# Will this change to a Trainium2 kernel pass its check?

The kernel runs 3 model parts in a row (whispe, codegen350, persimmon) on the 8 cores of one Trainium2 chip. It is written with Tile and Bass and kept as a source tree under src/, which a build step joins into one file. The check builds it, runs it in the instruction-level simulator with the race detector on, and compares the outputs with a reference. The source before the change passes.

## The change

~~~diff
--- a/src/codegen350/flow.py
+++ b/src/codegen350/flow.py
@@ -8,7 +8,7 @@
 from src.persimmon import enter as enter3
 from src.persimmon.merge import Merge
 from src.whispe import finish as finish1
-WEIGHTS = 15.0
+WEIGHTS = 22.0
 def run(kit):
     kit.arena.stage("codegen350.run")
     outs = finish1.buffers(kit) + buffers(kit) + enter3.buffers(kit)
@@ -21,17 +21,17 @@
     last, values = qkv.Turned(kit, attend.SHAPE, qkv.Q, (LAST,)), qkv.Values(kit, attend.SHAPE, qkv.V, (0, 1))
     out = keys.ops(0) + first.ops(1) + values.ops(4) + last.ops(6)
     def behind():
-        kit.stream.pump(8, gate=live.gate2)
+        kit.stream.pump(4, gate=live.gate2)
         finish1.send(kit, channel, live.gate2)
+        finish1.store(kit)
     out.append(Op(SP, 0.0, behind, out[:1]))
     one, zero = attend.block(kit, FIRST), attend.block(kit, LAST)
     out += one.ops(2, [values.last], keys.puts + first.puts)
     out += zero.ops(8, [values.last], keys.puts + last.puts)
     ups = [Up(kit, FIRST), Up(kit, LAST)]
-    out += ups[0].ops(10, 0.25, None, one.exps + zero.exps)
+    out += ups[0].ops(10, 0.1, None, one.exps + zero.exps)
     downs = [Down(kit, j, channel) for j in (FIRST, LAST)]
     out += downs[0].ops(11, 0.0, ups[0].gelus + [one.last])
-    out.append(Op(SP, 0.0, lambda: finish1.store(kit), [downs[0].sent]))
     out += ups[1].ops(20, 0.25, ups[0], ())
     enter = enter3.Enter(kit, channel)
     out += enter.ops(12, downs[0].sent)
--- a/src/persimmon/config.py
+++ b/src/persimmon/config.py
@@ -1,4 +1,4 @@
-from src.common.dims import AXES, P
+from src.common.dims import AXES, COLS, P
 from src.common.stream import Load
 IN = 2048
 HIDDEN = 1024
@@ -11,5 +11,5 @@
     down = ins["persimmon_w_down"].rearrange("(k p) c -> p k c", p=P)
     half = IN // P // 2
     out = [Load(f"persimmon.up{u}", "codegen350.run", [up[:, h + PAIR * u : h + PAIR * (u + 1), :] for h in (0, half)]) for u in range(half // PAIR)]
-    return out + [Load(f"persimmon.down{u}", "persimmon.down", [down[:, PAIR * u : PAIR * (u + 1), :]]) for u in range(HT // PAIR)]
+    return out + [Load(f"persimmon.down{n}", "persimmon.down", [down[:, :, n * COLS : (n + 1) * COLS]]) for n in range(IN // COLS)]
 
--- a/src/persimmon/down.py
+++ b/src/persimmon/down.py
@@ -1,15 +1,14 @@
 from src.common.dims import COLS, P
-from src.persimmon.config import HT, IN, PAIR
+from src.persimmon.config import HT
 BANKS = (4, 5, 6, 7)
 def run(kit, n, channel):
     nc, live = kit.nc, kit.live
     part = kit.sb("persimmon.part")
-    cols = slice(n * COLS, (n + 1) * COLS)
+    w = kit.stream.get(f"persimmon.down{n}").rearrange("p (k c) -> p k c", c=COLS)
     for t in range(2):
         ps = kit.ps("persimmon.down", BANKS, (P, COLS))
         for m in range(HT):
-            w = kit.stream.get(f"persimmon.down{m // PAIR}").rearrange("p (k c) -> p k c", c=IN)
-            nc.tensor.matmul(ps[:], lhsT=live.hid3[:, m, t * P : (t + 1) * P], rhs=w[:, m % PAIR, cols], start=m == 0, stop=m == HT - 1)
+            nc.tensor.matmul(ps[:], lhsT=live.hid3[:, m, t * P : (t + 1) * P], rhs=w[:, m, :], start=m == 0, stop=m == HT - 1)
         if t:
             nc.scalar.copy(part[:, t, :], ps[:])
         else:
--- a/src/persimmon/flow.py
+++ b/src/persimmon/flow.py
@@ -11,6 +11,8 @@
     with Channel(kit, outs, chunks + 3) as channel:
         for m in range(HT):
             up.run(kit, m)
+            if m == 0:
+                kit.stream.pump(chunks, gate=kit.live.gate3)
         finish2.run(kit, LAST)
         for n in range(2):
             finish2.keep(kit, LAST, n)
--- a/src/persimmon/up.py
+++ b/src/persimmon/up.py
@@ -6,7 +6,9 @@
         live.hid3 = kit.sb("persimmon.hid")
     ps = kit.ps("persimmon.up", BANKS, (P, BLOCK))
     for k in range(KT):
-        nc.tensor.matmul(ps[:], lhsT=live.w[:, k, m * P : (m + 1) * P], rhs=live.ng[:, :, k, :], start=k == 0, stop=k == KT - 1)
+        mm = nc.tensor.matmul(ps[:], lhsT=live.w[:, k, m * P : (m + 1) * P], rhs=live.ng[:, :, k, :], start=k == 0, stop=k == KT - 1)
+        if m == k == 0:
+            live.gate3 = mm
     r = kit.sb("persimmon.r")
     out = r[:].rearrange("p (t s i) -> p s t i", t=2, s=CORES, i=HALF)
     src = ps[:].rearrange("p (s t i) -> p s t i", s=CORES, t=2, i=HALF)
--- a/src/whispe/begin.py
+++ b/src/whispe/begin.py
@@ -3,7 +3,7 @@
 from src.common.planner import PE, Op
 from src.whispe import norm_a, out_proj, qkv
 from src.whispe.config import BLOCKS
-AHEAD = 13
+AHEAD = 9
 def loads(kit, first, rest):
     nc = kit.nc
     norm_a.load(kit)
@@ -17,7 +17,7 @@
     angles.load(kit, nc.sync)
     kit.stream.pump(2)
     out_proj.load(kit)
-    kit.stream.pump(AHEAD - 2)
+    kit.stream.pump(AHEAD - 4)
 def run(kit, first):
     softmax.prepare(kit, "whispe", kit.nc.vector.memset)
     ops = [Op(PE, 0.4, lambda: first.turn(0), ready=5.5)]
--- a/src/whispe/ffn.py
+++ b/src/whispe/ffn.py
@@ -1,6 +1,6 @@
 from src.common.dims import ACTF, COLS, KT, P, WIDTH
 from src.whispe.config import CHUNK, CHUNKS, ROWS
-UP, DOWN = (4, 5), (6, 7)
+UP, DOWN = (3, 4, 5), (6, 7)
 PER = CHUNK // P
 def up(kit, c):
     nc, live = kit.nc, kit.live
@@ -9,6 +9,7 @@
     for m in range(PER):
         for k in range(KT):
             nc.tensor.matmul(ps[:, m, :], lhsT=w[:, k, m * P : (m + 1) * P], rhs=live.h2[:, k, :], start=k == 0, stop=k == KT - 1)
+    for m in range(PER):
         nc.scalar.activation(hid[:, m, :], ps[:, m, :], ACTF.Gelu_apprx_tanh, bias=kit.vecs.col("whispe_b_up", c * PER + m))
     return hid
 def down(kit, c, hid):
--- a/src/whispe/flow.py
+++ b/src/whispe/flow.py
@@ -16,7 +16,7 @@
     out_proj.residual(kit)
     warm.matmuls(kit, 7, WAIT)
     out_proj.run(kit)
-    kit.stream.pump(3, gate=kit.live.gate1)
+    kit.stream.pump(9, gate=kit.live.gate1)
     out_proj.keep(kit)
 def mlp(kit):
     kit.arena.stage("whispe.ffn")
~~~

## Review

The diff moves weight prefetch: it changes the counts and gates of kit.stream.pump, AHEAD, the load list in src/persimmon/config.py, and the place of finish1.store. This look, from the name pump in the diff, asks where the stream is defined and where each pump, get, Load, gate and WEIGHTS use stands in src.

~~~text
$ grep -rnE 'pump\(|stream\.get|Load\(|gate[0-9]|WEIGHTS|AHEAD|class Stream|Stream\(' src
src/common/kit.py:8:        self.stream = Stream(self, loads)
src/common/stream.py:16:class Stream:
src/common/stream.py:28:    def pump(self, count, gate=None):
src/whispe/config.py:15:    out = [Load("whispe.qkv", "whispe.begin", [k_tiles("w_q"), k_tiles("w_k"), k_tiles("w_v")])]
src/whispe/config.py:17:    out += [Load(f"whispe.o{h}", "whispe.out", [w_o[:, h * KT // 2 : (h + 1) * KT // 2, :]]) for h in range(2)]
src/whispe/config.py:21:        out.append(Load(f"whispe.up{c}", "whispe.ffn", [up[:, :, c * CHUNK : (c + 1) * CHUNK]]))
src/whispe/config.py:22:        out.append(Load(f"whispe.down{c}", "whispe.ffn", [down[:, c * per : (c + 1) * per, :]]))
src/whispe/flow.py:19:    kit.stream.pump(3, gate=kit.live.gate1)
src/whispe/flow.py:26:        kit.stream.pump(3)
src/whispe/begin.py:6:AHEAD = 13
src/whispe/begin.py:11:    kit.stream.pump(1)
src/whispe/begin.py:14:    kit.stream.pump(2)
src/whispe/begin.py:18:    kit.stream.pump(2)
src/whispe/begin.py:20:    kit.stream.pump(AHEAD - 2)
src/whispe/ffn.py:7:    w = kit.stream.get(f"whispe.up{c}").rearrange("p (k c) -> p k c", c=CHUNK)
src/whispe/ffn.py:16:    w = kit.stream.get(f"whispe.down{c}").rearrange("p (k c) -> p k c", c=WIDTH)
src/whispe/out_proj.py:29:            w = kit.stream.get(f"whispe.o{k // (KT // 2)}").rearrange("p (k c) -> p k c", c=WIDTH)
src/whispe/out_proj.py:33:                live.gate1 = mm
src/whispe/qkv.py:11:        nc, h, w = self.kit.nc, self.kit.live.h, self.kit.stream.get("whispe.qkv")
src/persimmon/down.py:11:            w = kit.stream.get(f"persimmon.down{m // PAIR}").rearrange("p (k c) -> p k c", c=IN)
src/persimmon/config.py:13:    out = [Load(f"persimmon.up{u}", "codegen350.run", [up[:, h + PAIR * u : h + PAIR * (u + 1), :] for h in (0, half)]) for u in range(half // PAIR)]
src/persimmon/config.py:14:    return out + [Load(f"persimmon.down{u}", "persimmon.down", [down[:, PAIR * u : PAIR * (u + 1), :]]) for u in range(HT // PAIR)]
src/persimmon/merge.py:7:    slot = kit.stream.get(f"persimmon.up{k // PAIR}").rearrange("p (k c) -> p k c", c=HIDDEN)
src/codegen350/down.py:14:        w_o = kit.stream.get("codegen350.qkvo")[:, 3 * KT * P : 4 * KT * P]
src/codegen350/down.py:15:        down = kit.stream.get("codegen350.down").rearrange("p (k c) -> p k c", c=WIDTH)
src/codegen350/config.py:16:        Load("codegen350.qkvo", "codegen350.run", [k_tiles("w_q"), k_tiles("w_k"), k_tiles("w_v"), k_tiles("w_o")]),
src/codegen350/config.py:17:        Load("codegen350.up", "codegen350.run", [k_tiles("w_up")]),
src/codegen350/config.py:18:        Load("codegen350.down", "codegen350.run", [k_tiles("w_down")]),
src/codegen350/flow.py:11:WEIGHTS = 15.0
src/codegen350/flow.py:24:        kit.stream.pump(8, gate=live.gate2)
src/codegen350/flow.py:25:        finish1.send(kit, channel, live.gate2)
src/codegen350/flow.py:39:    out += Merge(kit).ops(18, WEIGHTS, [enter.sent])
src/codegen350/up.py:11:        w = kit.stream.get("codegen350.up").rearrange("p (k c) -> p k c", c=HIDDEN)
src/codegen350/qkv.py:12:        w, hg = self.kit.stream.get("codegen350.qkvo"), self.kit.live.hg
src/codegen350/qkv.py:19:                    self.kit.live.gate2 = mm
~~~

The result places Stream in src/common/stream.py, pump at line 28, with pumps in begin.py lines 11, 14, 18, 20, whispe/flow.py lines 19 and 26, and codegen350/flow.py line 24. This look, from the class line, asks how pump places a load in memory, what its gate orders, and how get resolves a name.

~~~text
$ cat -n src/common/stream.py | sed -n '1,60p'
1	from dataclasses import dataclass
2	from src.common.arena import Buf
3	from src.common.dims import BF16, P
4	from src.common.order import wait_for
5	SLOT = 4096
6	SLOTS = 16
7	SEMS = 12
8	TICKS = 16
9	@dataclass
10	class Load:
11	    name: str
12	    last: str
13	    views: list
14	def bufs(loads, first):
15	    return [Buf(f"ring{s}", (P, SLOT), BF16, first, loads[s::SLOTS][-1].last) for s in range(SLOTS)]
16	class Stream:
17	    def __init__(self, kit, loads):
18	        self.kit, self.slots, self.loads, self.next, self.ring = kit, {}, loads, 0, 0
19	        self.sems = [kit.tc.alloc_semaphore(f"stream{i}") for i in range(SEMS)]
20	    def fetch(self, tile, pairs, queue, gate=None):
21	        sem = self.sems[self.ring % SEMS]
22	        self.ring += 1
23	        with self.kit.tc.tile_critical(name="fetch", done={(sem, TICKS * len(pairs)): [tile[:]]}) as section:
24	            for out, view in pairs:
25	                queue.dma_start(out=out, in_=view).then_inc(sem, TICKS)
26	        if gate is not None:
27	            wait_for(self.kit, section, gate, "the exchange has the DMA engines")
28	    def pump(self, count, gate=None):
29	        for load in self.loads[self.next : self.next + count]:
30	            slot, at, pairs = self.kit.arena.take(f"ring{self.next % SLOTS}"), 0, []
31	            for view in load.views:
32	                n = 1
33	                for x in view.shape[1:]:
34	                    n *= x
35	                dst = slot[:, at : at + n]
36	                if len(view.shape) == 3:
37	                    dst = dst.rearrange("p (a b) -> p a b", a=view.shape[1])
38	                pairs.append((dst, view))
39	                at += n
40	            assert at <= SLOT, load.name
41	            self.fetch(slot, pairs, self.kit.nc.sync, gate)
42	            gate = None
43	            self.slots[load.name] = slot
44	            self.next += 1
45	    def get(self, name):
46	        return self.slots[name]
~~~

It showed 16 ring slots of 4096 columns and 12 semaphores: load i takes slot i modulo 16, its fetch takes semaphore ring modulo 12, and a gate holds the first load of a pump. Hazards: slot reuse before last read, semaphore reuse after 12 fetches, blocked sync queue. From the flow.py hunk: what surrounds the gate1 pump and the pump at line 26?

~~~text
$ cat -n src/whispe/flow.py | sed -n '1,50p'
1	from src.codegen350 import angles
2	from src.codegen350 import enter as enter2
3	from src.common import softmax, warm
4	from src.common.dims import ACTF
5	from src.common.exchange import Channel
6	from src.whispe import attend, ffn, out_proj
7	WAIT = 10
8	HANDOVER = 20
9	def attention(kit):
10	    kit.arena.stage("whispe.attend")
11	    with Channel(kit, attend.buffers(kit), len(attend.parts())) as channel:
12	        attend.run(kit, channel)
13	    kit.arena.stage("whispe.out")
14	    warm.table(kit, ACTF.Gelu_apprx_tanh)
15	    angles.run(kit, (4, 5))
16	    out_proj.residual(kit)
17	    warm.matmuls(kit, 7, WAIT)
18	    out_proj.run(kit)
19	    kit.stream.pump(3, gate=kit.live.gate1)
20	    out_proj.keep(kit)
21	def mlp(kit):
22	    kit.arena.stage("whispe.ffn")
23	    softmax.prepare(kit, "codegen350", kit.nc.gpsimd.memset)
24	    with Channel(kit, enter2.buffers(kit), 1) as channel:
25	        ffn.run(kit)
26	        kit.stream.pump(3)
27	        kit.arena.stage("codegen350.enter")
28	        enter2.run(kit, channel)
29	    warm.table(kit, ACTF.Exp)
30	    warm.matmuls(kit, 7, HANDOVER)
~~~

The stream lines show fetch as the taker of a stream semaphore through self.ring, but not whether anything else calls it. This look, from fetch and wait_for in src/common/stream.py, asks who else calls fetch, who calls wait_for, where arena.take and the tile helpers kit.sb and kit.ps are defined, and which constants size the loads.

~~~text
$ grep -rnE '\.fetch\(|wait_for|def (take|stage|sb|ps|wait_for)\b|tile_critical|alloc_semaphore|^(CHUNK|CHUNKS|PAIR|HT|COLS|KT|WIDTH|LAYERS|BLOCKS|HIDDEN|IN|P|ROWS|BANKS|UP)\b|bufs\(' src
src/schedule.py:14:    *consts.bufs(FIRST, LAST),
src/schedule.py:15:    *vecs.bufs("vecs1", FIRST, plan.FFN),
src/schedule.py:16:    *vecs.bufs("vecs2", FIRST, LAST),
src/schedule.py:26:        bufs = SHARED + stream.bufs(loads, FIRST) + plan.BUFS + plan2.BUFS + plan3.BUFS
src/common/kit.py:10:    def sb(self, name):
src/common/kit.py:12:    def ps(self, name, banks, shape, **kw):
src/common/arena.py:49:    def stage(self, name):
src/common/arena.py:52:    def take(self, name):
src/common/dims.py:2:P = 128
src/common/dims.py:8:WIDTH = 1024
src/common/dims.py:9:KT = WIDTH // P
src/common/dims.py:11:COLS = 512
src/common/vecs.py:3:def bufs(group, first, last):
src/common/vecs.py:18:        self.kit.stream.fetch(self.rows, pairs, queue)
src/common/stream.py:4:from src.common.order import wait_for
src/common/stream.py:14:def bufs(loads, first):
src/common/stream.py:19:        self.sems = [kit.tc.alloc_semaphore(f"stream{i}") for i in range(SEMS)]
src/common/stream.py:23:        with self.kit.tc.tile_critical(name="fetch", done={(sem, TICKS * len(pairs)): [tile[:]]}) as section:
src/common/stream.py:27:            wait_for(self.kit, section, gate, "the exchange has the DMA engines")
src/common/stream.py:41:            self.fetch(slot, pairs, self.kit.nc.sync, gate)
src/common/order.py:6:def wait_for(kit, later, earlier, reason):
src/common/consts.py:36:def bufs(first, last):
src/common/consts.py:44:        kit.stream.fetch(raw, [(raw[:], nc.inline_tensor(PARTS["eye"](), name="eye_table")[:, :])], nc.scalar)
src/common/consts.py:55:        kit.stream.fetch(raw, [(raw[:], table[:, :])], nc.sync)
src/common/exchange.py:2:from src.common.order import wait_for
src/common/exchange.py:17:            wait_for(self.kit, self.cc.last_trigger, gate, "the DMA engines are another exchange's")
src/common/softmax.py:3:ROWS = ((0, HEAD), (HEAD, P))
src/whispe/config.py:4:BLOCKS = TOKENS // BLOCK
src/whispe/config.py:5:ROWS = BLOCKS * OWN
src/whispe/config.py:7:HIDDEN = 4096
src/whispe/config.py:8:CHUNK = 512
src/whispe/config.py:9:CHUNKS = HIDDEN // CHUNK
src/whispe/norm_a.py:6:BANKS = ((4, 5), (6, 7))
src/whispe/norm_a.py:13:        kit.stream.fetch(tile, [(tile[:], x[t * P : (t + 1) * P, :])], nc.scalar if t % 2 else nc.sync)
src/whispe/begin.py:13:    kit.stream.fetch(b_v, [(b_v[:], kit.ins["whispe_b_v"][:].partition_broadcast(128))], nc.sync)
src/whispe/ffn.py:3:UP, DOWN = (4, 5), (6, 7)
src/whispe/out_proj.py:15:    kit.stream.fetch(live.xo, pairs + [(live.xo[ROWS : ROWS + 1, :], row("whispe_b_o"))], nc.sync)
src/whispe/out_proj.py:16:    kit.stream.fetch(live.hi, [(live.hi[ROWS : ROWS + 1, :], row("whispe_b_down"))], nc.sync)
src/whispe/out_proj.py:17:    kit.stream.fetch(live.y0, [(live.y0[ROWS : ROWS + 1, :], row("codegen350_b_down"))], nc.sync)
src/whispe/out_proj.py:18:    kit.stream.fetch(live.y1, [(live.y1[2 * OWN : 2 * OWN + 1, :], row("persimmon_b_down"))], nc.sync)
(55 lines in all)
~~~

whispe/flow.py shows gate1 taken after out_proj.run, the pump standing between run and keep, then the ffn inside a Channel; the grep showed fetches for consts, vecs, norm_a, begin and out_proj sharing the 12 semaphores. This look, from gate1 at out_proj.py line 33, asks which matmul is gate1, which banks out_proj holds and what keep does.

~~~text
$ cat -n src/whispe/out_proj.py | sed -n '1,60p'
1	import concourse.bass as bass
2	from src.common.dims import ALU, BLOCK, COLS, KT, OWN, WIDTH
3	from src.common.flip import flip_rows, gain_bias
4	from src.common.norms import Norm
5	from src.whispe.config import BLOCKS, ROWS
6	OUT, FLIP = (0, 1), (2, 3)
7	def load(kit):
8	    nc, live = kit.nc, kit.live
9	    live.xo, live.hi, live.lo = kit.sb("whispe.xo"), kit.sb("whispe.hi"), kit.sb("whispe.lo")
10	    live.y0, live.y1 = kit.sb("y0"), kit.sb("y1")
11	    nc.gpsimd.memset(live.y1[0:OWN, WIDTH:], 0.0)
12	    pid = nc.sync.partition_id()
13	    row = lambda name: kit.ins[name].rearrange("(o c) -> o c", o=1)
14	    pairs = [(live.xo[j * OWN : (j + 1) * OWN, :], kit.ins["whispe_x"][bass.ds(pid * OWN + j * BLOCK, OWN), :]) for j in range(BLOCKS)]
15	    kit.stream.fetch(live.xo, pairs + [(live.xo[ROWS : ROWS + 1, :], row("whispe_b_o"))], nc.sync)
16	    kit.stream.fetch(live.hi, [(live.hi[ROWS : ROWS + 1, :], row("whispe_b_down"))], nc.sync)
17	    kit.stream.fetch(live.y0, [(live.y0[ROWS : ROWS + 1, :], row("codegen350_b_down"))], nc.sync)
18	    kit.stream.fetch(live.y1, [(live.y1[2 * OWN : 2 * OWN + 1, :], row("persimmon_b_down"))], nc.sync)
19	def residual(kit):
20	    nc, live = kit.nc, kit.live
21	    live.out = [kit.ps("whispe.o", [b], (ROWS, COLS)) for b in OUT]
22	    for n, ps in enumerate(live.out):
23	        rhs = live.xo[: ROWS + 1, n * COLS : (n + 1) * COLS]
24	        nc.tensor.matmul(ps[:], lhsT=kit.consts.pick3[: ROWS + 1, :], rhs=rhs, start=True, stop=False, skip_group_check=True)
25	def run(kit):
26	    nc, live = kit.nc, kit.live
27	    for n, ps in enumerate(live.out):
28	        for k in range(KT):
29	            w = kit.stream.get(f"whispe.o{k // (KT // 2)}").rearrange("p (k c) -> p k c", c=WIDTH)
30	            rhs = w[:, k % (KT // 2), n * COLS : (n + 1) * COLS]
31	            mm = nc.tensor.matmul(ps[:], lhsT=live.mixed[:, k, :], rhs=rhs, start=False, stop=k == KT - 1, skip_group_check=True)
32	            if n == k == 0:
33	                live.gate1 = mm
34	    norm, n2 = Norm(kit, "whispe.lnm", 0, ROWS), kit.sb("whispe.n2")
35	    norm.stats([ps[:] for ps in live.out])
36	    norm.root()
37	    norm.center(n2[:, :COLS], live.out[0][:])
38	    norm.center_act(n2[:, COLS:], live.out[1][:])
39	    flipped = flip_rows(kit, "whispe.flip", FLIP, n2, 0, ROWS, kit.consts.eye)
40	    live.h2 = kit.sb("whispe.h2")
41	    gain_bias(kit, live.h2, flipped, "whispe_g_m", "whispe_b_m")
42	def keep(kit):
43	    nc, live = kit.nc, kit.live
44	    for n, ps in enumerate(live.out):
45	        cols = slice(n * COLS, (n + 1) * COLS)
46	        nc.scalar.copy(live.hi[:ROWS, cols], ps[:])
47	        nc.vector.tensor_tensor(live.lo[:, cols], ps[:], live.hi[:ROWS, cols], ALU.subtract)
~~~

gate1 is the first matmul of out_proj.run (lines 32-33), and out_proj holds banks 0 and 1 for live.out and 2 and 3 for the flip, so bank 3, which ffn UP gains, was lent to whispe.flip. This look, from class Channel in the flow.py lines, asks what the exchange waits for and what a gate orders against it.

~~~text
$ cat -n src/common/exchange.py | sed -n '1,60p'
1	from src.common.dims import GROUPS
2	from src.common.order import wait_for
3	class Channel:
4	    def __init__(self, kit, outs, sems, stream=None):
5	        self.kit = kit
6	        self.guard = kit.tc.collective(replica_groups=GROUPS, shared_outs=outs, sems=sems, stream=stream)
7	    def __enter__(self):
8	        self.cc = self.guard.__enter__()
9	        self.free = list(self.cc.sems)
10	        return self
11	    def __exit__(self, *args):
12	        return self.guard.__exit__(*args)
13	    def _send(self, dst, src, gate=None, **how):
14	        sem = self.free.pop(0)
15	        inc = self.cc.remote_dma_broadcast_einops(dst, src, remote_sem=sem, **how)
16	        if gate is not None:
17	            wait_for(self.kit, self.cc.last_trigger, gate, "the DMA engines are another exchange's")
18	        return self.cc.wait_inc(sem, inc, acquire=[dst])
19	    def gather(self, dst, src, pattern, gate=None):
20	        return self._send(dst, src, gate, repeat=pattern)
21	    def swap(self, dst, src, pattern):
22	        return self._send(dst, src, rearrange=pattern)
23	def gather(kit, dst, src, pattern, stream=None):
24	    with Channel(kit, [dst], 1, stream) as ch:
25	        return ch.gather(dst, src, pattern)
26	def swap(kit, dst, src, pattern, stream=None):
27	    with Channel(kit, [dst], 1, stream) as ch:
28	        return ch.swap(dst, src, pattern)
~~~

This look, from arena.take in stream.py line 30 and kit.sb and kit.ps in the grep, asks how arena.py places a buffer and when a slot or a PSUM bank is given again.

~~~text
$ cat -n src/common/arena.py | sed -n '1,80p'
1	from dataclasses import dataclass
2	from math import prod
3	from src.common.dims import BANK, BF16, F32
4	LIMIT = 204 * 1024
5	@dataclass(frozen=True)
6	class Buf:
7	    name: str
8	    shape: tuple
9	    dtype: object
10	    first: str
11	    last: str
12	    count: int = 1
13	    @property
14	    def bytes(self):
15	        size = prod(self.shape[1:]) * (2 if self.dtype is BF16 else 4)
16	        return -(-size // 32) * 32
17	def plan(bufs, stages):
18	    at = {s: i for i, s in enumerate(stages)}
19	    slots = [(b, i) for b in bufs for i in range(b.count)]
20	    slots.sort(key=lambda x: (-(at[x[0].last] - at[x[0].first] + 1) * x[0].bytes, x[0].name, x[1]))
21	    placed, out = [], {}
22	    for b, i in slots:
23	        lo, hi = at[b.first], at[b.last]
24	        assert lo <= hi, b
25	        taken = sorted((o, o + n) for o, n, l, h in placed if l <= hi and lo <= h)
26	        off = 0
27	        for s, e in taken:
28	            if off + b.bytes <= s:
29	                break
30	            off = max(off, e)
31	        placed.append((off, b.bytes, lo, hi))
32	        out[b.name, i] = off
33	    top = max(o + n for o, n, _, _ in placed)
34	    assert top <= LIMIT, f"the plan needs {top} bytes per partition"
35	    return out
36	class Arena:
37	    def __init__(self, tc, bufs, stages):
38	        self.bufs = {b.name: b for b in bufs}
39	        assert len(self.bufs) == len(bufs)
40	        self.offsets = plan(bufs, stages)
41	        self.at = {s: i for i, s in enumerate(stages)}
42	        self.now = 0
43	        self.turn = {}
44	        self.tc = tc
45	    def open(self, stack):
46	        self.sbuf = stack.enter_context(self.tc.sbuf_pool(name="arena", bufs=1))
47	        self.psum = stack.enter_context(self.tc.psum_pool(name="banks", bufs=1))
48	        return self
49	    def stage(self, name):
50	        assert self.at[name] >= self.now
51	        self.now = self.at[name]
52	    def take(self, name):
53	        b = self.bufs[name]
54	        assert self.at[b.first] <= self.now <= self.at[b.last], f"{name} is not planned for stage {self.now}"
55	        n = self.turn[name] = self.turn.get(name, -1) + 1
56	        return self.sbuf.tile(list(b.shape), b.dtype, name=f"{name}_{n}".replace(".", "_"), offset=self.offsets[name, n % b.count])
57	    def bank(self, name, index, shape, dtype=F32):
58	        n = self.turn[name] = self.turn.get(name, -1) + 1
59	        return self.psum.tile(list(shape), dtype, name=f"{name}_{n}".replace(".", "_"), offset=index * BANK)
60	    def turn_of(self, name, banks, shape, dtype=F32):
61	        n = self.turn.get(name, -1) + 1
62	        return self.bank(name, banks[n % len(banks)], shape, dtype)
~~~

exchange.py showed a gate holding only cc.last_trigger and wait_inc acquiring dst; arena.py showed tiles at fixed offsets over planned stages and banks at index times BANK. Open hazards: semaphore reuse, ring overwrite, bank 3, early store on SP, planner order. From the hunk in codegen350/flow.py: what stands around behind, store and the Up operations?

~~~text
$ cat -n src/codegen350/flow.py | sed -n '1,60p'
1	from src.codegen350 import attend, qkv
2	from src.codegen350.down import Down, buffers
3	from src.codegen350.flow_dims import FIRST, LAST
4	from src.codegen350.up import Up
5	from src.common import planner
6	from src.common.exchange import Channel
7	from src.common.planner import SP, Op
8	from src.persimmon import enter as enter3
9	from src.persimmon.merge import Merge
10	from src.whispe import finish as finish1
11	WEIGHTS = 15.0
12	def run(kit):
13	    kit.arena.stage("codegen350.run")
14	    outs = finish1.buffers(kit) + buffers(kit) + enter3.buffers(kit)
15	    with Channel(kit, outs, 4) as channel:
16	        planner.emit(ops(kit, channel), {**attend.SHAPE.pools()})
17	def ops(kit, channel):
18	    live = kit.live
19	    live.hid, live.mix = kit.sb("codegen350.hid"), kit.sb("codegen350.mix")
20	    keys, first = qkv.Turned(kit, attend.SHAPE, qkv.K, (0, 1)), qkv.Turned(kit, attend.SHAPE, qkv.Q, (FIRST,))
21	    last, values = qkv.Turned(kit, attend.SHAPE, qkv.Q, (LAST,)), qkv.Values(kit, attend.SHAPE, qkv.V, (0, 1))
22	    out = keys.ops(0) + first.ops(1) + values.ops(4) + last.ops(6)
23	    def behind():
24	        kit.stream.pump(8, gate=live.gate2)
25	        finish1.send(kit, channel, live.gate2)
26	    out.append(Op(SP, 0.0, behind, out[:1]))
27	    one, zero = attend.block(kit, FIRST), attend.block(kit, LAST)
28	    out += one.ops(2, [values.last], keys.puts + first.puts)
29	    out += zero.ops(8, [values.last], keys.puts + last.puts)
30	    ups = [Up(kit, FIRST), Up(kit, LAST)]
31	    out += ups[0].ops(10, 0.25, None, one.exps + zero.exps)
32	    downs = [Down(kit, j, channel) for j in (FIRST, LAST)]
33	    out += downs[0].ops(11, 0.0, ups[0].gelus + [one.last])
34	    out.append(Op(SP, 0.0, lambda: finish1.store(kit), [downs[0].sent]))
35	    out += ups[1].ops(20, 0.25, ups[0], ())
36	    enter = enter3.Enter(kit, channel)
37	    out += enter.ops(12, downs[0].sent)
38	    out += downs[1].ops(22, 0.25, ups[1].gelus + [zero.last, enter.sent])
39	    out += Merge(kit).ops(18, WEIGHTS, [enter.sent])
40	    return out
~~~

codegen350/flow.py showed behind at lines 23-26 doing pump and finish1.send on SP after out[:1], and store at line 34 formerly waiting on downs[0].sent. This look, from finish1 imported at line 10, asks what send and store do in finish.py, on which engine, and which whispe lines take PSUM banks or set the begin order.

~~~text
$ grep -rnE 'finish|sent|store|def (send|keep|buffers)|\.gather\(|\.swap\(|nc\.sync|kit\.ps\(|fetch\(|live\.y[01]|\.load\(|pump|gate|Buf\("(y0|y1|whispe\.(hid|up|ffn|rows|tail))' src/whispe
src/whispe/flow.py:19:    kit.stream.pump(3, gate=kit.live.gate1)
src/whispe/flow.py:26:        kit.stream.pump(3)
src/whispe/norm_a.py:13:        kit.stream.fetch(tile, [(tile[:], x[t * P : (t + 1) * P, :])], nc.scalar if t % 2 else nc.sync)
src/whispe/norm_a.py:45:            self.ps = [self.kit.ps("whispe.turn", [b], (P, 4, BLOCK), dtype=BF16) for b in BANKS[self.j % 2]]
src/whispe/plan.py:20:    Buf("whispe.rows", (P, 2, P), BF16, ATTEND, ATTEND, 2),
src/whispe/plan.py:30:    Buf("whispe.hid", (P, 4, ROWS), BF16, FFN, FFN, 3),
src/whispe/finish.py:5:    nc.scalar.copy(live.y0[:ROWS, :COLS], live.down[0][:])
src/whispe/finish.py:6:    nc.vector.tensor_copy(live.y0[:ROWS, COLS:], live.down[1][:])
src/whispe/finish.py:7:def buffers(kit):
src/whispe/finish.py:8:    kit.live.y0all = kit.sb("y0all")
src/whispe/finish.py:9:    return [kit.live.y0all[:]]
src/whispe/finish.py:10:def send(kit, channel, gate):
src/whispe/finish.py:11:    channel.gather(kit.live.y0all[:], kit.live.y0[:ROWS, :], "R p c -> S p R c", gate)
src/whispe/finish.py:12:def store(kit):
src/whispe/finish.py:16:        kit.nc.sync.dma_start(out=rows, in_=kit.live.y0all[j * OWN : (j + 1) * OWN, :, :])
src/whispe/begin.py:9:    norm_a.load(kit)
src/whispe/begin.py:10:    first.load(nc.sync)
src/whispe/begin.py:11:    kit.stream.pump(1)
src/whispe/begin.py:13:    kit.stream.fetch(b_v, [(b_v[:], kit.ins["whispe_b_v"][:].partition_broadcast(128))], nc.sync)
src/whispe/begin.py:14:    kit.stream.pump(2)
src/whispe/begin.py:16:    rest.load(nc.sync)
src/whispe/begin.py:17:    angles.load(kit, nc.sync)
src/whispe/begin.py:18:    kit.stream.pump(2)
src/whispe/begin.py:19:    out_proj.load(kit)
src/whispe/begin.py:20:    kit.stream.pump(AHEAD - 2)
src/whispe/ffn.py:8:    ps, hid = kit.ps("whispe.up", UP, (P, PER, ROWS)), kit.sb("whispe.hid")
src/whispe/ffn.py:24:    live.down = [kit.ps("whispe.down", [b], (ROWS, COLS)) for b in DOWN]
src/whispe/out_proj.py:10:    live.y0, live.y1 = kit.sb("y0"), kit.sb("y1")
src/whispe/out_proj.py:11:    nc.gpsimd.memset(live.y1[0:OWN, WIDTH:], 0.0)
src/whispe/out_proj.py:12:    pid = nc.sync.partition_id()
src/whispe/out_proj.py:15:    kit.stream.fetch(live.xo, pairs + [(live.xo[ROWS : ROWS + 1, :], row("whispe_b_o"))], nc.sync)
src/whispe/out_proj.py:16:    kit.stream.fetch(live.hi, [(live.hi[ROWS : ROWS + 1, :], row("whispe_b_down"))], nc.sync)
src/whispe/out_proj.py:17:    kit.stream.fetch(live.y0, [(live.y0[ROWS : ROWS + 1, :], row("codegen350_b_down"))], nc.sync)
src/whispe/out_proj.py:18:    kit.stream.fetch(live.y1, [(live.y1[2 * OWN : 2 * OWN + 1, :], row("persimmon_b_down"))], nc.sync)
src/whispe/out_proj.py:21:    live.out = [kit.ps("whispe.o", [b], (ROWS, COLS)) for b in OUT]
src/whispe/out_proj.py:33:                live.gate1 = mm
src/whispe/out_proj.py:42:def keep(kit):
src/whispe/attend.py:6:def buffers(kit):
src/whispe/attend.py:18:            channel.swap(kit.live.mixed[:, :, a:b], kit.live.mix[:, :, a:b], "R p S c -> S p R c")
src/whispe/qkv.py:13:        self.ps = self.kit.ps("whispe.proj", BANKS, (P, 2, HEAD) if self.i == V else (P, n))
~~~

finish.py lines 11-16 showed store as a sync DMA of y0all, the tile that send gathers, so it needs no down; begin.py gives 1+2+2+5 loads, flow.py 9 and 3. From chunks, gate3, cols and Merge in the diff: does src/persimmon use chunks as 4, leave a stale cols or IN, and use banks or engines that WEIGHTS moves?

~~~text
$ grep -rnE 'chunks|stage\(|\bcols\b|\bIN\b|HT\b|PAIR|BANKS|kit\.ps\(|Op\(|fetch\(|live\.(w|ng|hid3)\b|nc\.sync|import .*COLS' src/persimmon
src/persimmon/down.py:1:from src.common.dims import COLS, P
src/persimmon/down.py:2:from src.persimmon.config import HT, IN, PAIR
src/persimmon/down.py:3:BANKS = (4, 5, 6, 7)
src/persimmon/down.py:7:    cols = slice(n * COLS, (n + 1) * COLS)
src/persimmon/down.py:9:        ps = kit.ps("persimmon.down", BANKS, (P, COLS))
src/persimmon/down.py:10:        for m in range(HT):
src/persimmon/down.py:11:            w = kit.stream.get(f"persimmon.down{m // PAIR}").rearrange("p (k c) -> p k c", c=IN)
src/persimmon/down.py:12:            nc.tensor.matmul(ps[:], lhsT=live.hid3[:, m, t * P : (t + 1) * P], rhs=w[:, m % PAIR, cols], start=m == 0, stop=m == HT - 1)
src/persimmon/config.py:3:IN = 2048
src/persimmon/config.py:5:HT = HIDDEN // P
src/persimmon/config.py:8:PAIR = 2
src/persimmon/config.py:12:    half = IN // P // 2
src/persimmon/config.py:13:    out = [Load(f"persimmon.up{u}", "codegen350.run", [up[:, h + PAIR * u : h + PAIR * (u + 1), :] for h in (0, half)]) for u in range(half // PAIR)]
src/persimmon/config.py:14:    return out + [Load(f"persimmon.down{u}", "persimmon.down", [down[:, PAIR * u : PAIR * (u + 1), :]]) for u in range(HT // PAIR)]
src/persimmon/flow.py:3:from src.common.dims import COLS
src/persimmon/flow.py:6:from src.persimmon.config import HT, IN
src/persimmon/flow.py:8:    kit.arena.stage("persimmon.up")
src/persimmon/flow.py:9:    chunks = IN // COLS
src/persimmon/flow.py:11:    with Channel(kit, outs, chunks + 3) as channel:
src/persimmon/flow.py:12:        for m in range(HT):
src/persimmon/flow.py:18:        kit.arena.stage("persimmon.down")
src/persimmon/flow.py:19:        for n in range(chunks):
src/persimmon/flow.py:24:        finish.run(kit, chunks - 2)
src/persimmon/flow.py:25:        finish.store(kit, 0, chunks - 1, channel)
src/persimmon/flow.py:26:        finish.run(kit, chunks - 1)
src/persimmon/flow.py:27:        finish.store(kit, chunks - 1, chunks, channel)
src/persimmon/merge.py:3:from src.persimmon.config import HIDDEN, HT, PAIR
src/persimmon/merge.py:7:    slot = kit.stream.get(f"persimmon.up{k // PAIR}").rearrange("p (k c) -> p k c", c=HIDDEN)
src/persimmon/merge.py:8:    return slot[:, half * PAIR + k % PAIR, :]
src/persimmon/merge.py:12:        self.w = kit.live.w = kit.sb("persimmon.w")
src/persimmon/merge.py:21:            self.ps = self.kit.ps("persimmon.bias", [BANK], (P, HT))
src/persimmon/merge.py:31:            a = Op(ACT, act(HIDDEN), lambda k=k: self.scale(k), [], rank, 0.3, ready=ready + k)
src/persimmon/merge.py:32:            out += [a, Op(DVE, 1.35, lambda k=k: self.add(k), [a], rank, 0.3)]
src/persimmon/merge.py:33:        for m in range(HT):
src/persimmon/merge.py:34:            tens.append(Op(PE, 0.45, lambda m=m: self.products(m), list(needs) + tens[-1:], rank, 0.3, ready=ready + KT))
src/persimmon/merge.py:35:        return out + tens + [Op(DVE, 0.15, self.bias, list(tens), rank)]
src/persimmon/plan.py:2:from src.common.dims import BF16, BLOCK, COLS, CORES, F32, KT, OWN, P, WIDTH
src/persimmon/plan.py:3:from src.persimmon.config import HIDDEN, HT, IN
src/persimmon/plan.py:10:    Buf("persimmon.bias", (P, HT), F32, BEFORE, UP),
src/persimmon/plan.py:17:    Buf("persimmon.hid", (P, HT, BLOCK), BF16, UP, DOWN),
(67 lines in all)
~~~

persimmon/flow.py line 9 makes chunks 2048/512 = 4, so the gate3 pump takes the four down loads; the changed down.py, not config.py, drops cols. Merge takes bank BANK by persimmon.bias. From kit.ps and ffn UP in the diff: which bank numbers does each tile in src use, and who shares bank 3?

~~~text
$ grep -rnE '^[A-Z_, ]*(BANKS?|OUT|FLIP|UP|DOWN|PS|TURN)[A-Z_, ]* = |pools|\.ps\(|bank\(|turn_of\(|flip_rows\(|warm\.matmuls|angles\.run' src
src/common/flip.py:2:def flip_rows(kit, name, banks, x, lo, hi, eye):
src/common/flip.py:6:        ps = kit.ps(name, [b], (P, half, n), dtype=BF16)
src/common/warm.py:3:    ps = kit.ps("warm", [bank], (P, COLS))
src/common/kit.py:13:        return self.arena.turn_of(name, banks, shape, **kw)
src/common/arena.py:57:    def bank(self, name, index, shape, dtype=F32):
src/common/arena.py:60:    def turn_of(self, name, banks, shape, dtype=F32):
src/common/arena.py:62:        return self.bank(name, banks[n % len(banks)], shape, dtype)
src/common/dims.py:4:GROUPS = [list(range(CORES))]
src/common/dims.py:12:BANK = 2048
src/common/dims.py:13:EPS = 1e-05
src/common/vecs.py:21:        ps = self.kit.ps("vecs.turn", [bank], (P, P), dtype=BF16)
src/common/heads.py:6:STEPS = BLOCK // P
src/common/heads.py:24:    def pools(self):
src/common/heads.py:36:        ps = self.ps[c] = kit.ps(a.name + ".scores", a.scores, (P, COLS))
src/common/heads.py:51:        self.ps["row"] = self.kit.ps(self.a.name + ".row", [self.a.row], (P, BLOCK))
src/common/heads.py:59:        ps = self.ps["keys", pair] = kit.ps(a.name + ".keys", a.keys, (P, 2, BLOCK))
src/common/heads.py:98:        self.mixed, self.rows = self.kit.ps(self.a.name + ".mixed", [self.a.mixed], (P, STEPS, 2, PITCH)), self.kit.sb(self.a.name + ".rows")
src/common/heads.py:106:        self.turned = self.kit.ps(self.a.name + ".keys", self.a.keys, (P, STEPS, P), dtype=BF16)
src/common/planner.py:24:def order(ops, pools):
src/common/planner.py:34:        if op.pool and len(takes[op.pool]) >= pools[op.pool]:
src/common/planner.py:35:            last = freed_by[takes[op.pool][-pools[op.pool]]]
src/common/planner.py:51:def emit(ops, pools):
src/common/planner.py:52:    ordered, length = order(ops, pools)
src/whispe/flow.py:15:    angles.run(kit, (4, 5))
src/whispe/flow.py:17:    warm.matmuls(kit, 7, WAIT)
src/whispe/flow.py:30:    warm.matmuls(kit, 7, HANDOVER)
src/whispe/norm_a.py:6:BANKS = ((4, 5), (6, 7))
src/whispe/norm_a.py:45:            self.ps = [self.kit.ps("whispe.turn", [b], (P, 4, BLOCK), dtype=BF16) for b in BANKS[self.j % 2]]
src/whispe/plan.py:6:NORM, ATTEND, OUT, FFN = STAGES
src/whispe/ffn.py:3:UP, DOWN = (4, 5), (6, 7)
src/whispe/ffn.py:8:    ps, hid = kit.ps("whispe.up", UP, (P, PER, ROWS)), kit.sb("whispe.hid")
src/whispe/ffn.py:24:    live.down = [kit.ps("whispe.down", [b], (ROWS, COLS)) for b in DOWN]
src/whispe/out_proj.py:6:OUT, FLIP = (0, 1), (2, 3)
src/whispe/out_proj.py:21:    live.out = [kit.ps("whispe.o", [b], (ROWS, COLS)) for b in OUT]
src/whispe/out_proj.py:39:    flipped = flip_rows(kit, "whispe.flip", FLIP, n2, 0, ROWS, kit.consts.eye)
src/whispe/attend.py:19:    planner.emit(heads.work(kit, SHAPE, range(BLOCKS), put), SHAPE.pools())
src/whispe/qkv.py:4:BANKS = (0, 1, 2, 3)
src/whispe/qkv.py:13:        self.ps = self.kit.ps("whispe.proj", BANKS, (P, 2, HEAD) if self.i == V else (P, n))
src/persimmon/down.py:3:BANKS = (4, 5, 6, 7)
src/persimmon/down.py:9:        ps = kit.ps("persimmon.down", BANKS, (P, COLS))
(62 lines in all)
~~~

The list stopped at 40 of 62 lines: whispe.flip takes banks 2 and 3, ffn 3 to 7, but codegen350 banks were not shown, so Merge's bank stays open. The listing pointed to order and emit in planner.py. From WEIGHTS and Op in the diff: can a ready time or rate break a dependency or a pool order?

~~~text
$ cat -n src/common/planner.py | sed -n '1,70p'
1	from collections import defaultdict
2	from dataclasses import dataclass, field
3	PE, ACT, DVE, POOL, SP, NET = "PE", "ACT", "DVE", "POOL", "SP", "NET"
4	HOP = 0.08
5	def pe(*columns):
6	    return sum(n / 1950 + 0.01 for n in columns)
7	def act(n, count=1):
8	    return count * (0.2 + n * 0.00083)
9	def dve(n, count=1):
10	    return count * (0.08 + n * 0.00104)
11	def net(megabytes):
12	    return 3.5 + 3 * megabytes
13	@dataclass(eq=False)
14	class Op:
15	    engine: str
16	    cost: float
17	    emit: object
18	    after: list = field(default_factory=list)
19	    rank: float = 0.0
20	    patience: float = 0.0
21	    pool: str = None
22	    frees: list = field(default_factory=list)
23	    ready: float = 0.0
24	def order(ops, pools):
25	    end, busy, takes, freed_by = {}, defaultdict(float), defaultdict(list), {}
26	    for op in ops:
27	        for taker in op.frees:
28	            freed_by[taker] = op
29	    left, out = list(ops), []
30	    def start(op):
31	        if any(a not in end for a in op.after):
32	            return None
33	        at = max([busy[op.engine], op.ready] + [end[a] + (HOP if a.engine != op.engine else 0.0) for a in op.after])
34	        if op.pool and len(takes[op.pool]) >= pools[op.pool]:
35	            last = freed_by[takes[op.pool][-pools[op.pool]]]
36	            if last not in end:
37	                return None
38	            at = max(at, end[last] + HOP)
39	        return at
40	    while left:
41	        starts = [(at + op.patience, op.rank, at, i) for i, op in enumerate(left) if (at := start(op)) is not None]
42	        assert starts, "the stage's work waits for itself"
43	        _, _, at, i = min(starts)
44	        op = left.pop(i)
45	        end[op] = busy[op.engine] = at + op.cost
46	        if op.pool:
47	            takes[op.pool].append(op)
48	        out.append((at, op))
49	    out.sort(key=lambda x: x[0])
50	    return [op for _, op in out], max(end.values())
51	def emit(ops, pools):
52	    ordered, length = order(ops, pools)
53	    for op in ordered:
54	        op.emit()
55	    return length
~~~

planner.py lines 31 and 33 hold every operation behind its after list and lines 34-38 behind its pool's freeing operation; ready enters the start time at line 33, and patience weighs in the choice of the next operation at line 41. codegen350 banks, including Merge's, were not shown, nor the library's handling of overlapping tiles and reused semaphores; those stay open. The question for the check: does the changed kernel build, run clean and match?

## Verdict

1. The change delays loads (begin 10, gate1 9, ffn 3, gate2 4, gate3 4, total 30), recuts persimmon down, gives ffn bank 3, stores y0all early and retimes Merge and Up.
2. Ring: stream.py line 30 takes slots by load index, and the load count and order stay, so slots and arena lifetimes stay. Loads 26-29 take slots 10-13 in persimmon.up, before their planned last stage persimmon.down.
3. Stream semaphores: line 21 goes by fetch order. The begin.py fetches still precede the postponed loads, so the mapping likely stays; the load 13 that shares xo's semaphore now comes after gate1, later than before. The library's reuse rule was not read.
4. Queue: gate1 (out_proj.py 31-33) and gate3 are matmuls emitted before their pumps, so sync does not wait on later work.
5. Store: finish.py 12-16 reads only y0all, which send acquires (exchange.py 18). It follows send; its trigger waits on gate2, not on a store. The trigger's engine was not read.
6. Bank 3: whispe.flip is read by gain_bias before ffn. Overlap ordering by Tile is likely, not read.
7. Values: each down load is 8 x 512 = 4096 columns, which is SLOT; w[:, m, :] keeps the same products.
8. Weightiest risk: retiming Merge. planner.py 31-37 keeps dependencies and pools, but its bank's sharers stay open. Likely clean.

Forecast: passes.

## The check

~~~text
tile_stack_whispe_codegen350_persimmon.py: 45 modules, 1472 lines
Relative error of output 0 in the simulator: 3.338e-03
Relative error of output 1 in the simulator: 4.806e-03
Relative error of output 2 in the simulator: 5.596e-03
1 passed
~~~

## What the pass rests on

The check passed with the changed kernel, so no hazard fired, though the pass shows no cause. The nine-load pump stands behind out_proj.run, and its loads 17 and 18 reuse the slots of whispe.o0 and whispe.o1. From sbuf.tile with offset in arena.py line 56: where does the library say when an overlapped tile is released?

~~~text
$ grep -rnE 'release|waiting for tile slot|overlap|after.*(released|freed)' docs
(library or docs, not printed)
~~~

The grep pointed to docs/trainium-docs/programming-models/02-tile.md line 48, which lets tiles with offsets overlap and makes the first write to a tile wait until every tile written before it to those bytes has been used for the last time. This look asks what those lines say of a newer tile written over an older one.

~~~text
$ cat -n docs/trainium-docs/programming-models/02-tile.md | sed -n '34,68p'
(library or docs, not printed)
~~~

02-tile.md line 48 says a first write waits for the last use of tiles written earlier on the bytes. The early store's safety then rests on standing behind finish1.send. From wait_inc and shared_outs in exchange.py: what does tile.py say of accesses to shared outputs before the wait?

~~~text
$ grep -rnE 'shared_outs|acquire=|def wait_inc|before it is written|never written|unwritten|uninitiali' lib/concourse/tile.py
(library or docs, not printed)
~~~

The grep pointed to the collective class in lib/concourse/tile.py, with shared_outs at line 692 and wait_inc at line 727 passing acquire at line 800. This look asks what wait_inc does for the acquired buffer, and what a reader issued ahead of it gets.

~~~text
$ cat -n lib/concourse/tile.py | sed -n '727,806p'
(library or docs, not printed)
~~~

This look, from store in src/whispe/finish.py line 12, asks what the store reads and writes, and on which engine.

~~~text
$ cat -n src/whispe/finish.py | sed -n '1,20p'
1	from src.common.dims import BLOCK, COLS, CORES, OWN
2	from src.whispe.config import BLOCKS, ROWS
3	def run(kit):
4	    nc, live = kit.nc, kit.live
5	    nc.scalar.copy(live.y0[:ROWS, :COLS], live.down[0][:])
6	    nc.vector.tensor_copy(live.y0[:ROWS, COLS:], live.down[1][:])
7	def buffers(kit):
8	    kit.live.y0all = kit.sb("y0all")
9	    return [kit.live.y0all[:]]
10	def send(kit, channel, gate):
11	    channel.gather(kit.live.y0all[:], kit.live.y0[:ROWS, :], "R p c -> S p R c", gate)
12	def store(kit):
13	    out = kit.outs[0]
14	    for j in range(BLOCKS):
15	        rows = out[j * BLOCK : (j + 1) * BLOCK, :].rearrange("(r i) c -> i r c", r=CORES)
16	        kit.nc.sync.dma_start(out=rows, in_=kit.live.y0all[j * OWN : (j + 1) * OWN, :, :])
~~~

By the docstring, when acquire names a buffer that the peers wrote, whatever this core reads from it or writes to it afterwards is held until the arrivals, and finish.py line 16 shows the store as a sync DMA of y0all. A reader ahead of wait_inc is not listed. This patch only exchanges the two calls in behind; does the store then read y0all without waiting for the arrivals?

The change stores y0all directly behind finish1.send instead of after downs[0].sent. Its guard is the order of the two calls: send ends in wait_inc with acquire of y0all, and the accesses traced later wait for the peers' rows. With store traced ahead of send, that wait does not cover the row DMAs of finish.py line 16, so they should read y0all before the broadcast has filled it, with bytes unwritten or left by another tensor.

~~~diff
--- a/src/codegen350/flow.py
+++ b/src/codegen350/flow.py
@@ -22,8 +22,8 @@
     out = keys.ops(0) + first.ops(1) + values.ops(4) + last.ops(6)
     def behind():
         kit.stream.pump(4, gate=live.gate2)
+        finish1.store(kit)
         finish1.send(kit, channel, live.gate2)
-        finish1.store(kit)
     out.append(Op(SP, 0.0, behind, out[:1]))
     one, zero = attend.block(kit, FIRST), attend.block(kit, LAST)
     out += one.ops(2, [values.last], keys.puts + first.puts)
~~~

Bad read: the simulator should stop at the store's DMA of y0all with "uninitialized" or "potentially conflicting", since no arrival wait precedes it. Less likely, the build refuses it or RaceCondition is named.

~~~text
tile_stack_whispe_codegen350_persimmon.py: 45 modules, 1472 lines
E   concourse.bass_interp.WorkerFailure: Worker process crashed during simulation: 1 (exit code 1), 2 (exit code 1), 3 (exit code 1), 4 (exit code 1), 5 (exit code 1), 6 (exit code 1), 7 (exit code 1), 8 (exit code 1)
E   Worker 1 raised RuntimeError: Attempt to read data for sbuf tensor y0all_0_1463 (id: 147) accessed memory that's potentially conflicting with
E     - ring14_0_969 (debug: Some(OpDebugInfo(OpDebugInfoData { op_name: None, tensorizer_id: None, filename: Some("tile_stack_whispe_codegen350_persimmon.py"), lineno: Some(78), bass_funcname: Some("common_arena__Arena.take"), kernel_name: Some("test_tile_stack_whispe_codegen350_persimmon:timed_kernel"), 
E     - ring15_0_974 (debug: Some(OpDebugInfo(OpDebugInfoData { op_name: None, tensorizer_id: None, filename: Some("tile_stack_whispe_codegen350_persimmon.py"), lineno: Some(78), bass_funcname: Some("common_arena__Arena.take"), kernel_name: Some("test_tile_stack_whispe_codegen350_persimmon:timed_kernel"), 
E    [len(self.mem_ids) = 217]
E   caused by RuntimeError: in instruction I-1536: OpDebugInfo(OpDebugInfoData { op_name: None, tensorizer_id: None, filename: Some("tile_stack_whispe_codegen350_persimmon.py"), lineno: Some(750), bass_funcname: Some("whispe_finish__store"), kernel_name: Some("test_tile_stack_whispe_codegen350_persimmon:timed_kernel"), 
E   (The other workers' errors are in this exception's `raised`, and on stderr.)
1 failed
~~~

## Why

The early store in codegen350/flow.py holds because behind calls finish1.store after finish1.send. Through exchange.py, send ends in wait_inc with acquire of y0all; by the wait_inc docstring in lib/concourse/tile.py, when acquire names a buffer that the peers wrote, whatever this core reads from it or writes to it afterwards is held until the arrivals. The changed kernel passed; with just the two calls exchanged, worker 1 raised in whispe_finish__store, on a read of y0all for which the message names ring14 and ring15. The runs do not isolate the other parts of the change, which were run together. In these runs, the store of y0all traced ahead of the send that fills it failed, and the store traced behind that send held.

Read before the verdict: src/common/stream.py:1-60, src/whispe/flow.py:1-50, src/whispe/out_proj.py:1-60, src/common/exchange.py:1-60, src/common/arena.py:1-80, src/codegen350/flow.py:1-60, src/common/planner.py:1-70.
